# Will this change to a Trainium2 kernel pass its check?

The kernel runs 3 model parts in a row (pythia, phi, minicpm) on the 8 cores of one Trainium2 chip. It is written with Tile and Bass and kept as a source tree under src/, which a build step joins into one file. The check builds it, runs it in the instruction-level simulator with the race detector on, and compares the outputs with a reference. The source before the change passes.

## The change

~~~diff
--- a/src/minicpm/ffn.py
+++ b/src/minicpm/ffn.py
@@ -1,6 +1,7 @@
 from src.common.base import ACT, ALU, D, KD, P
 from src.common.exchange import Rows, all_to_all
 from src.common.norm import inverse_rms, sum_over
+from src.common.order import free_of
 from src.common.pe import GROUPS
 from src.common.reduce import group_sums
 from src.minicpm.config import B, BL, DOWN, EPS, GATE_UP, GW, HW, KT_F, REM
@@ -45,12 +46,15 @@
     for t in tiles:
         for rows, (a, w) in list(zip(GROUPS, COLUMNS))[-1 if part is REST else 0 :]:
             weights = GATE_UP.of(k.wg, t, 2)[:, :, a : a + w]
-            k.mm(_of_part(_gate_up_bank(k, rows)[:, :, 0:w], part), k.h2t[:, t, :], _of_part(weights, part))
+            inst = k.mm(_of_part(_gate_up_bank(k, rows)[:, :, 0:w], part), k.h2t[:, t, :], _of_part(weights, part))
+            free_of(k.tc, inst, k.parts_read, "they read other columns of the bank")
 def gated_activation(k, part):
     gu, gz = _gate_up_bank(k), _of_part(k.gz[:], part)
     gate, up = (_of_part(gu[:, j, :], part) for j in range(2))
-    k.act.activation(gz, gate, ACT.Silu, scale=k.r2[:])
-    return k.dve.scalar_tensor_tensor(_of_part(k.hid[:], part), up, k.r2[:], gz, ALU.mult, ALU.mult)
+    silu = k.act.activation(gz, gate, ACT.Silu, scale=k.r2[:])
+    product = k.dve.scalar_tensor_tensor(_of_part(k.hid[:], part), up, k.r2[:], gz, ALU.mult, ALU.mult)
+    k.parts_read += [silu, product]
+    return product
 def hid_transposes(k, part):
     banks = [k.whole16("hid", g) for g in range(4)]
     last, rest = GROUPS[3], slice(KT_F * B, KT_F * B + B)
@@ -103,8 +107,10 @@
     sum_of_squares(k)
     gate_up(k, (*range(0, 10, 2), *range(1, 10, 2)))
     rms_of_x2(k)
+    gate_up(k, range(10, KD, 2))
+    k.parts_read = []
     for part in PARTS:
-        gate_up_part(k, (*range(10, KD, 2), *range(11, KD, 2)), part)
+        gate_up_part(k, range(11, KD, 2), part)
         k.activated = gated_activation(k, part)
     for part in PARTS:
         hid_transposes(k, part)
~~~

## Review

The diff edits src/minicpm/ffn.py in gate_up_part, gated_activation and the main feed-forward function. This look opens the file from its first line to learn what PARTS, REST, _of_part and _gate_up_bank are.

~~~text
$ cat -n src/minicpm/ffn.py | sed -n '1,78p'
1	from src.common.base import ACT, ALU, D, KD, P
2	from src.common.exchange import Rows, all_to_all
3	from src.common.norm import inverse_rms, sum_over
4	from src.common.pe import GROUPS
5	from src.common.reduce import group_sums
6	from src.minicpm.config import B, BL, DOWN, EPS, GATE_UP, GW, HW, KT_F, REM
7	COLUMNS = ((0, 192), (192, 192), (384, 192), (576, 224))
8	REST = "rest"
9	PARTS = (REST, range(0, KT_F // 2), range(KT_F // 2, KT_F))
10	def _gate_up_bank(k, rows=slice(0, P)):
11	    return k.whole("gate_up")[rows, 0:448].rearrange("p (j n) -> p j n", j=2)
12	def clear_gate_slots(k):
13	    k.dve.memset(_gate_up_bank(k, slice(0, 96))[:, :, 192:224], 0.0)
14	def _x2t(k, half):
15	    return k.x2t[:, 10 * half : 10 * half + 10]
16	def load_silu_table(k):
17	    k.act.activation(k.gz[:, 0:1], k.mhalf[:, 0:1], ACT.Silu)
18	def square_x2(k):
19	    for half in range(2):
20	        k.act.activation(k.sq2[:, 10 * half : 10 * half + 10], _x2t(k, half), ACT.Square)
21	def apply_g_m(k):
22	    done = []
23	    for odd, lo, hi in ((0, 0, 2), (0, 2, 5), (1, 0, 5), (0, 5, 10), (1, 5, 10)):
24	        tiles = slice(2 * lo + odd, 2 * hi, 2)
25	        gain = k.gmt[:, tiles].unsqueeze(2).to_broadcast([P, hi - lo, B])
26	        done.append(k.mul("v", k.h2t[:, tiles, :], _x2t(k, odd)[:, lo:hi, :], gain))
27	    return done
28	def sum_of_squares(k):
29	    sum_over(k, k.sqs[:], k.sq2[:].rearrange("p t b -> p b t"))
30	def rms_of_x2(k):
31	    acc = k.whole("squares")[:, 0:1]
32	    for rows in GROUPS:
33	        k.mm(acc[rows, :], k.sqs[:], k.ones[:, 0:1], start=True)
34	    inverse_rms(k, k.r2[:], acc, D, EPS)
35	def gate_up(k, tiles):
36	    for t in tiles:
37	        for rows, (a, w) in zip(GROUPS, COLUMNS):
38	            out = _gate_up_bank(k, rows)[:, :, 0:w]
39	            k.mm(out, k.h2t[:, t, :], GATE_UP.of(k.wg, t, 2)[:, :, a : a + w], start=t == 0)
40	def _of_part(columns, part):
41	    if part is REST:
42	        return columns[..., KT_F * B :]
43	    return columns[..., 0 : KT_F * B].rearrange("q ... (p t) -> q ... p t", t=KT_F)[..., part.start : part.stop]
44	def gate_up_part(k, tiles, part):
45	    for t in tiles:
46	        for rows, (a, w) in list(zip(GROUPS, COLUMNS))[-1 if part is REST else 0 :]:
47	            weights = GATE_UP.of(k.wg, t, 2)[:, :, a : a + w]
48	            k.mm(_of_part(_gate_up_bank(k, rows)[:, :, 0:w], part), k.h2t[:, t, :], _of_part(weights, part))
49	def gated_activation(k, part):
50	    gu, gz = _gate_up_bank(k), _of_part(k.gz[:], part)
51	    gate, up = (_of_part(gu[:, j, :], part) for j in range(2))
52	    k.act.activation(gz, gate, ACT.Silu, scale=k.r2[:])
53	    return k.dve.scalar_tensor_tensor(_of_part(k.hid[:], part), up, k.r2[:], gz, ALU.mult, ALU.mult)
54	def hid_transposes(k, part):
55	    banks = [k.whole16("hid", g) for g in range(4)]
56	    last, rest = GROUPS[3], slice(KT_F * B, KT_F * B + B)
57	    if part is REST:
58	        k.tr(banks[3][0:REM, rest], k.hid[last, KT_F * B :], k.ident[last, last])
59	        k.copy_words("a", k.hidr[:], banks[3][0:REM, rest])
60	        return
61	    for t in part:
62	        for rows, bank in zip(GROUPS, banks):
63	            k.tr(bank[rows, B * t : B * t + B], k.hid[rows, t : KT_F * B : KT_F], k.ident[rows, rows])
64	    cols = slice(B * part.start, B * part.stop)
65	    for g, (rows, bank) in enumerate(zip(GROUPS, banks)):
66	        k.copy_words("va"[g % 2], k.hidt[rows].rearrange("p t b -> p (t b)")[:, cols], bank[rows, cols])
67	def down_bank(k, half):
68	    return k.whole("down", half)[:, 0:HW]
69	def residual(k):
70	    for half in range(2):
71	        for g, rows in enumerate(GROUPS):
72	            k.mm(down_bank(k, half)[rows, :], k.own[:, 2 * g + half, :], k.part[:], start=True)
73	def down(k):
74	    def tile_(hid, w, half, groups=range(4)):
75	        for g in groups:
76	            at = GW * (g - groups[0]) + HW * half
77	            k.mm(down_bank(k, half)[GROUPS[g], :], hid, w[:, at : at + HW])
78	    for hid, w in ((k.hidr[:], k.wdr[:]), *((k.hidt[:, t, :], DOWN.of(k.wd, t)) for t in range(KT_F - 1))):
~~~

The file shows that REST takes the columns from KT_F * B on and the ranges take interleaved ones below that, in one gate_up bank, and that each part's matmuls and reads name different columns. The diff imports free_of from src.common.order. Where is free_of defined and called, and where does parts_read appear?

~~~text
$ grep -rnE 'free_of|parts_read|def .*order|add_dep|remove_dep|nosync|desync' src
src/common/order.py:5:def free_of(tc, inst, others, reason):
src/common/exchange.py:4:from src.common.order import free_of, hold
src/common/exchange.py:54:        return free_of(self.tc, inst, self.triggers, "the arrivals cover the data")
~~~

The first look left open what the main feed-forward function does around the hunk at line 103. This look reads the rest of src/minicpm/ffn.py. What order do sum_of_squares, gate_up, rms_of_x2 and the parts have, and does anything read the gate_up bank later?

~~~text
$ cat -n src/minicpm/ffn.py | sed -n '78,135p'
78	    for hid, w in ((k.hidr[:], k.wdr[:]), *((k.hidt[:, t, :], DOWN.of(k.wd, t)) for t in range(KT_F - 1))):
79	        for half in range(2):
80	            tile_(hid, w, half)
81	    for half, letter in enumerate("va"):
82	        for n, groups in enumerate((range(2), range(2, 4))):
83	            tile_(k.hidt[:, KT_F - 1, :], k.wdl[n][:], half, groups)
84	        k.copy(letter, k.psend[:, HW * half : HW * half + HW], down_bank(k, half))
85	def send_shares(k):
86	    all_to_all(k, k.shares, k.psend[:], "R (g S i) f -> S (R i) (g f)", i=BL, g=len(GROUPS))
87	def sum_shares(k):
88	    for half, letter in enumerate("va"):
89	        acc = k.whole("out", half)[:, 0:HW]
90	        group_sums(k, acc, k.sel4[:], k.shares, HW * half)
91	        k.copy(letter, k.fin[:, HW * half : HW * half + HW], acc)
92	def send_out(k):
93	    rows = Rows.in_groups(k.fin[:], k.rows_of_out, BL)
94	    k.xch.all_to_root(k.xch.flow(), rows.pieces, [k.rows_of_out])
95	def store_out(k):
96	    for half, queue in enumerate((k.sp, k.act)):
97	        rows = slice(B // 2 * half, B // 2 * half + B // 2)
98	        k.xch.store(queue, k.out[rows, :], k.rows_of_out[rows, :])
99	def ffn(k):
100	    square_x2(k)
101	    k.x2_is_here, *_ = apply_g_m(k)
102	    yield
103	    sum_of_squares(k)
104	    gate_up(k, (*range(0, 10, 2), *range(1, 10, 2)))
105	    rms_of_x2(k)
106	    for part in PARTS:
107	        gate_up_part(k, (*range(10, KD, 2), *range(11, KD, 2)), part)
108	        k.activated = gated_activation(k, part)
109	    for part in PARTS:
110	        hid_transposes(k, part)
111	    down(k)
112	    send_shares(k)
113	    yield
114	    k.wait("shares")
115	    sum_shares(k)
116	    send_out(k)
117	    yield
118	    store_out(k)
119	    k.xch.settle()
120	    k.xch.close()
~~~

The grep over src/ showed free_of defined at src/common/order.py line 5, one caller at src/common/exchange.py line 54, and no parts_read before the change; ffn lines 99 to 110 gave the order of the parts, and no gate_up access after them was seen in lines 78 to 120. What does free_of take from the instruction, and when in Tile's life is it applied?

~~~text
$ cat -n src/common/order.py | sed -n '1,40p'
1	from concourse import mybir
2	def hold(tc, inst, after, reason):
3	    sync = mybir.DependencyInfo(mybir.DependencyClass.Sync, mybir.DependencyReason.DATA)
4	    tc.add_manual_dep(inst, after.ins.name, sync, reason=reason)
5	def free_of(tc, inst, others, reason):
6	    for other in others:
7	        tc.declare_no_dep(inst.ins, other.ins, reason=reason)
8	    return inst
~~~

free_of receives what k.mm and k.act.activation return, and k.whole gives the bank. Where are mm, tr, whole and the gate_up bank defined?

~~~text
$ grep -rnE 'def (mm|tr|whole|whole16|bank|inverse_rms|copy)\b|gate_up|GROUPS =|__slots__|KT_F =|clear_gate|"squares"' src
src/pythia/config.py:26:GROUPS = [(i, 0, FIRST) for i in range(NT)] + [(i, CUT, NCH - FIRST) for i in range(NT - 1)]
src/pythia/passes.py:15:GROUPS = ((0, 2), (2, 5), (5, 8))
src/common/norm.py:21:def inverse_rms(k, out, squares, width, eps):
src/common/base.py:11:GROUPS = [list(range(CORES))]
src/common/layer.py:22:    def mm(self, out, weights, moving, start=False, stop=True):
src/common/layer.py:24:    def tr(self, out, in_, ident=None):
src/common/layer.py:31:    def copy(self, letter, out, in_):
src/common/arena.py:67:    def bank(self, owner, purpose, at, shape, dtype):
src/common/arena.py:99:    def bank(self, purpose, shape, dtype=F32, at=None):
src/common/pe.py:2:GROUPS = [slice(32 * g, 32 * g + 32) for g in range(4)]
src/minicpm/mix.py:6:from src.minicpm.ffn import clear_gate_slots, load_silu_table, residual
src/minicpm/mix.py:70:    clear_gate_slots(k)
src/minicpm/config.py:17:KT_F = 6
src/minicpm/layer.py:8:from src.minicpm.loads import cache as cache_loads, gate_up, query_weights, rope_keys_of_all, vectors, w_o, w_q
src/minicpm/layer.py:21:    k.stream.run("minicpm_filled", gate_up(k, "filled"))
src/minicpm/layer.py:40:    def whole(self, purpose, at=None):
src/minicpm/layer.py:42:    def whole16(self, purpose, at=None):
src/minicpm/plan.py:116:    "gate_up": 1,
src/minicpm/plan.py:117:    "squares": 7,
src/minicpm/attention.py:8:from src.minicpm.loads import gate_up
src/minicpm/attention.py:80:    k.stream.run("minicpm_gate_up0", gate_up(k, "score"))
src/minicpm/attention.py:99:    k.stream.run("minicpm_gate_up1", gate_up(k, "more"))
src/minicpm/attention.py:111:    k.stream.run("minicpm_gate_up2", gate_up(k, "context"))
src/minicpm/ffn.py:10:def _gate_up_bank(k, rows=slice(0, P)):
src/minicpm/ffn.py:11:    return k.whole("gate_up")[rows, 0:448].rearrange("p (j n) -> p j n", j=2)
src/minicpm/ffn.py:12:def clear_gate_slots(k):
src/minicpm/ffn.py:13:    k.dve.memset(_gate_up_bank(k, slice(0, 96))[:, :, 192:224], 0.0)
src/minicpm/ffn.py:31:    acc = k.whole("squares")[:, 0:1]
src/minicpm/ffn.py:35:def gate_up(k, tiles):
src/minicpm/ffn.py:38:            out = _gate_up_bank(k, rows)[:, :, 0:w]
src/minicpm/ffn.py:44:def gate_up_part(k, tiles, part):
src/minicpm/ffn.py:48:            k.mm(_of_part(_gate_up_bank(k, rows)[:, :, 0:w], part), k.h2t[:, t, :], _of_part(weights, part))
src/minicpm/ffn.py:50:    gu, gz = _gate_up_bank(k), _of_part(k.gz[:], part)
src/minicpm/ffn.py:104:    gate_up(k, (*range(0, 10, 2), *range(1, 10, 2)))
src/minicpm/ffn.py:107:        gate_up_part(k, (*range(10, KD, 2), *range(11, KD, 2)), part)
src/minicpm/loads.py:25:def gate_up(k, stage):
~~~

free_of calls declare_no_dep on inst.ins for each earlier reader, after the matmul is built, so the change drops the waits of later matmuls for parts_read. Which lines of lib/concourse define declare_no_dep, and which text treats an engine reading a PSUM bank while the PE writes it?

~~~text
$ grep -rnE 'declare_no_dep|no_dep|[Bb]ank.*(collision|conflict|same|while|read|hazard)|(same|2KB|zero) (psum |PSUM )?(bank|region)' lib/concourse
(library or docs, not printed)
~~~

The change lets the PE write columns of the gate_up bank while another engine may read other columns of it. What do the pages under docs/ say about a PSUM bank read and written at the same time?

~~~text
$ grep -rnE '[Bb]ank.*(collision|conflict|same|while|concurrent|fatal|hazard|race)|(same|2KB) (psum |PSUM )?bank|declare_no_dep' docs
(library or docs, not printed)
~~~

The diff hands the result of k.mm to free_of and stores the results of k.act.activation; the grep placed mm at src/common/layer.py line 22. What does mm return, and how are its start and stop flags passed on?

~~~text
$ cat -n src/common/layer.py | sed -n '1,60p'
1	from src.common.arena import Scope
2	from src.common.base import ACT, ALU, F32, P
3	from src.common.constants import zeros
4	from src.common.exchange import Exchange
5	from src.common.pipeline import Handshake
6	from src.common.stream import Stream
7	class Core:
8	    def __init__(self, tc, arena):
9	        self.tc, self.nc, self.arena = tc, tc.nc, arena
10	        self.stream, self.xch, self.hands = Stream(tc), Exchange(tc, arena), Handshake(tc)
11	        self.shared = Scope(arena, "shared")
12	class Layer(Scope):
13	    def __init__(self, core, ins, out):
14	        super().__init__(core.arena, self.NAME, core.shared)
15	        self.tc, self.nc, self.ins, self.out = core.tc, core.nc, ins, out
16	        self.stream, self.xch, self.hands = core.stream, core.xch, core.hands
17	        nc = core.nc
18	        self.pe, self.act, self.dve, self.pool, self.sp = nc.tensor, nc.scalar, nc.vector, nc.gpsimd, nc.sync
19	        self.start()
20	    def start(self):
21	        pass
22	    def mm(self, out, weights, moving, start=False, stop=True):
23	        return self.pe.matmul(out, weights, moving, start=start, stop=stop, skip_group_check=True)
24	    def tr(self, out, in_, ident=None):
25	        return self.pe.transpose(out, in_, self.ident[:] if ident is None else ident)
26	    def idle(self, out, wait, moving=None):
27	        moving = zeros(self, out.shape[-1]) if moving is None else moving
28	        return [self.mm(out, zeros(self, P), moving, start=True) for _ in range(self.WARM[wait])]
29	    def engine(self, letter):
30	        return {"v": self.dve, "a": self.act, "p": self.pool}[letter]
31	    def copy(self, letter, out, in_):
32	        engine = self.engine(letter)
33	        return (engine.copy if letter == "a" else engine.tensor_copy)(out=out, in_=in_)
34	    def copy_words(self, letter, out, in_):
35	        return self.copy(letter, out.bitcast(F32), in_.bitcast(F32))
36	    def add(self, letter, out, in0, in1):
37	        return self.engine(letter).tensor_tensor(out=out, in0=in0, in1=in1, op=ALU.add)
38	    def mul(self, letter, out, in0, in1):
39	        return self.engine(letter).tensor_tensor(out=out, in0=in0, in1=in1, op=ALU.mult)
40	    def affine(self, letter, out, in_, gain, bias=None):
41	        if letter == "a":
42	            if bias is None:
43	                return self.act.mul(out, in_, gain)
44	            return self.act.activation(out=out, in_=in_, func=ACT.Identity, scale=gain, bias=bias)
45	        add = {} if bias is None else {"op1": ALU.add}
46	        return self.engine(letter).tensor_scalar(out=out, in0=in_, scalar1=gain, scalar2=bias, op0=ALU.mult, **add)
47	    def gelu(self, out, in_, bias):
48	        return self.act.activation(out=out, in_=in_, func=ACT.Gelu_apprx_tanh, bias=bias, scale=1.0)
~~~

layer.py lines 22 and 23 showed that mm returns the PE instruction with start False and stop True by default. The grep in docs/ pointed to trainium-docs/memories/02-psum.md line 206 for the conflict rule and line 189 for the error. Does that rule reach a PE write and a read of other bytes of one bank and quadrant, and are there exceptions?

~~~text
$ cat -n docs/trainium-docs/memories/02-psum.md | sed -n '160,220p'
(library or docs, not printed)
~~~

The grep in lib/ gave declare_no_dep at tile_rust.pyi line 707, einsum.py line 600 on written bits, and no conflict check. The grep in docs/ pointed to programming-models/02-tile.md lines 303 and 327, on which waits Tile sets within a PSUM tensor and which a declare_no_dep removes. Does a removal after the matmul is built take effect, or is it refused?

~~~text
$ cat -n docs/trainium-docs/programming-models/02-tile.md | sed -n '296,332p'
(library or docs, not printed)
~~~

The conflict rule matters only if the gate_up tile is one bank for all the parts. The grep over src/ gave whole at src/minicpm/layer.py line 40 and "gate_up": 1 at src/minicpm/plan.py line 116. What does whole return for gate_up, a PSUM bank of one tile or something else?

~~~text
$ cat -n src/minicpm/layer.py | sed -n '14,60p'
14	def cache(k):
15	    k.stream.run("minicpm_cache", cache_loads(k, 0, 1))
16	def more_cache(k):
17	    k.stream.run("minicpm_more_cache", [*rope_keys_of_all(k), *cache_loads(k, 2)], k.xch.last_send)
18	def early(k):
19	    k.stream.run("minicpm_early", [w_o(k)])
20	def filled(k):
21	    k.stream.run("minicpm_filled", gate_up(k, "filled"))
22	class MiniCPM(Layer):
23	    NAME = "minicpm"
24	    TILES, BANKS, SHARDS, WARM = plan.TILES, plan.BANKS, config.SHARDS, config.WARM
25	    FLOWS = config.FLOWS
26	    STAGES = {
27	        "hand": hand, "fetch": fetch, "cache": cache, "more_cache": more_cache, "prepare": prepare,
28	        "early": early, "filled": filled, "turn": turn_x, "ask": ask, "absorb": absorb, "keys": keys, "score": score,
29	        "more": more,
30	        "context": context_stage, "mix": mix, "x2": x2, "ffn": ffn,
31	    }
32	    def start(self):
33	        self.banks = [self.bank("whole", [P, BANK], at=n) for n in range(8)]
34	        self.banks16 = [b[:].bitcast(BF16) for b in self.banks]
35	    def receives(self):
36	        self.qrecv, self.kvrecv, self.shares = (self.inbox[0:B, cols] for cols in (QUERIES, LATENT, slice(None)))
37	        self.mrecv = self.inbox[:, MIXED]
38	        self.rows_of_out = self.nc.dram_tensor("minicpm_rows", [B, D], BF16)[:, :]
39	        return [self.inbox[:], self.x2t[:], self.rows_of_out]
40	    def whole(self, purpose, at=None):
41	        return self.banks[self.bank_number(purpose, at)][:]
42	    def whole16(self, purpose, at=None):
43	        return self.banks16[self.bank_number(purpose, at)]
44	    def wait(self, name, moving=None):
45	        return self.idle(self.whole("wait", name), name, moving)
~~~

The grep gave the line "gate_up": 1 at src/minicpm/plan.py line 116 beside "squares": 7 at line 117. Is this table one of PSUM bank numbers, and does another purpose share bank 1 with gate_up?

~~~text
$ cat -n src/minicpm/plan.py | sed -n '88,135p'
88	    "psend": held([P, GW], "ffn"),
89	    "fin": held([P, GW], "ffn"),
90	}
91	BANKS = {
92	    "whole": (0, 1, 2, 3, 4, 5, 6, 7),
93	    "wait": {"queries": 3, "mix": 2, "x2": 0, "shares": 7},
94	    "x": (0, 1),
95	    "rows": 0,
96	    "rms": 2,
97	    "w_uk": (1, 2),
98	    "new": 1,
99	    "queries": 2,
100	    "turned": 0,
101	    "absorbed": (0, 1),
102	    "rope": 3,
103	    "keys": (0, 2),
104	    "staging": (((2, 3), (2, 3)), ((2, 3), (0, 1)), ((4, 5), (6, 7)), ((4, 5), (6, 7))),
105	    "position": (6, 7),
106	    "columns": 5,
107	    "received": (3, 0, 1),
108	    "scores": ((0, 1, 2, 3), (4, 5, 6, 7)),
109	    "weights": {(0, 0): (0, 1), (0, 2): (2, 3), (1, 0): (1, 3), (1, 2): (4, 5), (1, 3): (1, 3)},
110	    "context": (0, 2),
111	    "reciprocals": (2, 6),
112	    "heads": (0, 1, 2),
113	    "mix": (0, 1, 3, 4, 7),
114	    "w_o": (2, 6),
115	    "x2": (3, 4),
116	    "gate_up": 1,
117	    "squares": 7,
118	    "hid": (0, 1, 3, 4),
119	    "down": (2, 6),
120	    "out": (0, 1),
121	}
~~~

The plan lines showed gate_up is bank 1, and bank 1 is also listed under hid and out; src/minicpm/layer.py lines 33 and 41 make it one tile of the whole bank. The docs pages said that simultaneous PE writes and other engines' reads conflict per bank and quadrant even at disjoint columns, and that the detector checks this. The question for the run: does the removed wait raise such a conflict?

## Verdict

1. The change runs the even tiles from 10 before the parts and declares each later part matmul free of the activation and product of earlier parts.
2. Before, the parts' matmuls and reads all used gate_up, bank 1 (plan.py line 116), one tile (layer.py lines 33, 41). The Tile page says that Tile orders accesses to one bank within a PSUM tensor, other than a pair of matmuls or PE transposes, so a part's matmuls waited for the previous part's reads.
3. Now free_of (order.py lines 5 to 8) removes these pairs. After the REST matmuls, the PE goes on to range(0, 3) while Silu and the product read bank 1 on the scalar and vector engines. The lines read show no other wait on those readers.
4. Byte overlap is closed: _of_part (ffn.py lines 40 to 43) gives REST columns from 192 on and the ranges disjoint interleaved ones. Accumulation is closed: only t == 0 starts (line 39), and each column still gets every tile once before its read.
5. Bank conflict weighs most. The reads span all 128 partitions (line 50), the matmuls write the quadrants of GROUPS, so bank and quadrant are shared. The PSUM page says that unordered accesses of two engines there are reported whatever their bytes. This likely fires.
6. Open: hid also names bank 1 (plan.py line 118), and its transposes could lose waits on the same readers; declare_no_dep itself was not read, but a refusal is unlikely. Both weigh less than step 5.

Forecast: data race.

## The check

~~~text
tile_stack_pythia_phi_minicpm.py: 47 modules, 2998 lines
E   concourse.bass_interp.WorkerRaceCondition: Worker process crashed during simulation: 1 (exit code 1), 2 (exit code 1), 3 (exit code 1), 4 (exit code 1), 5 (exit code 1), 6 (exit code 1), 7 (exit code 1), 8 (exit code 1)
E   Worker 1 raised bass_rust.PsumBankConflict: PSUM bank conflict (core 0): Activation READ(minicpm_whole_b1_101) and the earlier PE WRITE(minicpm_whole_b1_101) both use PSUM bank 1, partitions 0-31, and nothing orders them: the earlier instruction is PE instruction #4219 and engine Activation is only synchronized with PE instructions through #4209. Two engines may not access one 2048-byte PSUM bank within the same 32-partition quadrant at the same time, reads included and whether or not their bytes overlap (here partitions 0-31 on PE and 0-127 on Activation): the bank is one single-ported RAM per partition and the hardware does not arbitrate. On trn2 the NEFF runs to completion and NRT reports TRAINIUM_NC_ERROR_TYPE_PSUM_COLLISION (NRT_EXEC_COMPLETED_WITH_ERR, code 1004), a colliding read can return corrupted data and a colliding Activation or DVE write is mostly dropped; measured for every pairing of a PE write, an Activation read or write and a DVE read or write in one block, clean across quadrants and across banks. Order the two with a semaphore wait, or put them on different ba
E   Prior Instruction I-10024 :  PE Matmult out=[dt.float32@minicpm_whole_b1_101_set:[[512, 32], [224, 2], [6, 32], [1, 3]]] in=[dt.bfloat16@minicpm_wg4_8839_set+1600:[[6400, 128], [3200, 2], [6, 32], [1, 3]], dt.bfloat16@minicpm_h2t_9934_set+416:[[640, 128], [1, 32]]] start_tensor_calc=False stop_tensor_calc=True tile_size=(128, 32) tile_position=(0, 0) ldweights=False  layer=timed_kernel
E   Current Instruction I-10017 : ACT Activation wait:S[Pool_88]>=129 out=[dt.float32@minicpm_gz_9244_set+192:[[224, 128], [1, 32]]] in=[dt.float32@minicpm_whole_b1_101_set+192:[[512, 128], [1, 32]], 0, dt.float32@minicpm_r2_9989_set:[[1, 128], [1, 1]], 0] func=ActivationFunctionType.Silu  update:S[Activation_88]++1 layer=timed_kernel
E   Prior WRITE AP: PhysicalAccessPattern(ap=[[512, 32], [224, 2], [6, 32], [1, 3]], offset=0, dtype=dt.float32, dynamic_ap_info=None, memref='minicpm_whole_b1_101', memsetref='minicpm_whole_b1_101_set', shape_register=None, bass_ap=None)
E   Current READ AP: PhysicalAccessPattern(ap=[[512, 128], [1, 32]], offset=192, dtype=dt.float32, dynamic_ap_info=None, memref='minicpm_whole_b1_101', memsetref='minicpm_whole_b1_101_set', shape_register=None, bass_ap=None)
E   Prior Instruction Traceback:
E     File "test_sim_stack_pythia_phi_minicpm.py", line 1161, in test_tile_stack_pythia_phi_minicpm
E       _rtest()
E     File "test_sim_stack_pythia_phi_minicpm.py", line 867, in test_tile_stack_pythia_phi_minicpm
E       _ret = tile_stack_pythia_phi_minicpm_kernel(tc, ins, outs)
E     File "src/main.py:34, in tile_stack_pythia_phi_minicpm_kernel
E       common_program__run(tc, LAYERS, TIMELINE, ins, outs)
E     File "src/common/program.py:35, in common_program__run
E       common_program__Program(ctx, tc, layers, timeline, ins, outs).run()
E     File "src/common/program.py:25, in run
E       pieces[stage] = next(pieces[stage], None) or pieces[stage]
E     File "src/minicpm/ffn.py:113, in minicpm_ffn__ffn
E       minicpm_ffn__gate_up_part(k, range(11, common_base__KD, 2), part)
E     File "src/minicpm/ffn.py:49, in minicpm_ffn__gate_up_part
E       inst = k.mm(minicpm_ffn___of_part(minicpm_ffn___gate_up_bank(k, rows)[:, :, 0:w], part), k.h2t[:, t, :], minicpm_ffn___of_part(weights, part))
E     File "src/common/layer.py:23, in mm
E       return self.pe.matmul(out, weights, moving, start=start, stop=stop, skip_group_check=True)
E   Current Instruction Traceback:
E     File "test_sim_stack_pythia_phi_minicpm.py", line 1161, in test_tile_stack_pythia_phi_minicpm
E       _rtest()
E     File "test_sim_stack_pythia_phi_minicpm.py", line 867, in test_tile_stack_pythia_phi_minicpm
E       _ret = tile_stack_pythia_phi_minicpm_kernel(tc, ins, outs)
E     File "src/main.py:34, in tile_stack_pythia_phi_minicpm_kernel
E       common_program__run(tc, LAYERS, TIMELINE, ins, outs)
E     File "src/common/program.py:35, in common_program__run
E       common_program__Program(ctx, tc, layers, timeline, ins, outs).run()
E     File "src/common/program.py:25, in run
E       pieces[stage] = next(pieces[stage], None) or pieces[stage]
E     File "src/minicpm/ffn.py:114, in minicpm_ffn__ffn
E       k.activated = minicpm_ffn__gated_activation(k, part)
E     File "src/minicpm/ffn.py:54, in minicpm_ffn__gated_activation
E       silu = k.act.activation(gz, gate, common_base__ACT.Silu, scale=k.r2[:])
E   (The other workers' errors are in this exception's `raised`, and on stderr.)
1 failed
~~~

## Finding the cause

The run answered the question: the detector raised PsumBankConflict on bank 1 between the REST Silu and a matmul of range(0, 3), tile 13 (h2t offset 416, 32 per tile). It names the pair that the removed waits leave unordered. Does the kernel pass when Tile keeps these waits and the even tiles still run ahead of the parts?

The message names the Silu of REST (ffn.py line 54, offset 192, partitions 0-127) against a PE matmul of the next part (line 49, offset 0, partitions 0-31), both in bank 1. Its output steps [6, 32], [1, 3] from offset 0 are those of range(0, 3). The scalar engine is synchronized with PE instructions through #4209, the matmul is #4219. Tile would have made the matmul wait for the Silu, but the free_of call added after it declares both Silu and product in parts_read no dependency. The columns differ, yet the message calls the bank a single-ported RAM per partition and counts a conflict within a quadrant whether or not the bytes overlap, so disjoint columns do not excuse the missing order. Hoisting the even tiles has no share in this: gate_up runs on the PE before the first Silu.

~~~diff
--- a/src/minicpm/ffn.py
+++ b/src/minicpm/ffn.py
@@ -1,7 +1,6 @@
 from src.common.base import ACT, ALU, D, KD, P
 from src.common.exchange import Rows, all_to_all
 from src.common.norm import inverse_rms, sum_over
-from src.common.order import free_of
 from src.common.pe import GROUPS
 from src.common.reduce import group_sums
 from src.minicpm.config import B, BL, DOWN, EPS, GATE_UP, GW, HW, KT_F, REM
@@ -46,15 +45,12 @@
     for t in tiles:
         for rows, (a, w) in list(zip(GROUPS, COLUMNS))[-1 if part is REST else 0 :]:
             weights = GATE_UP.of(k.wg, t, 2)[:, :, a : a + w]
-            inst = k.mm(_of_part(_gate_up_bank(k, rows)[:, :, 0:w], part), k.h2t[:, t, :], _of_part(weights, part))
-            free_of(k.tc, inst, k.parts_read, "they read other columns of the bank")
+            k.mm(_of_part(_gate_up_bank(k, rows)[:, :, 0:w], part), k.h2t[:, t, :], _of_part(weights, part))
 def gated_activation(k, part):
     gu, gz = _gate_up_bank(k), _of_part(k.gz[:], part)
     gate, up = (_of_part(gu[:, j, :], part) for j in range(2))
-    silu = k.act.activation(gz, gate, ACT.Silu, scale=k.r2[:])
-    product = k.dve.scalar_tensor_tensor(_of_part(k.hid[:], part), up, k.r2[:], gz, ALU.mult, ALU.mult)
-    k.parts_read += [silu, product]
-    return product
+    k.act.activation(gz, gate, ACT.Silu, scale=k.r2[:])
+    return k.dve.scalar_tensor_tensor(_of_part(k.hid[:], part), up, k.r2[:], gz, ALU.mult, ALU.mult)
 def hid_transposes(k, part):
     banks = [k.whole16("hid", g) for g in range(4)]
     last, rest = GROUPS[3], slice(KT_F * B, KT_F * B + B)
@@ -108,7 +104,6 @@
     gate_up(k, (*range(0, 10, 2), *range(1, 10, 2)))
     rms_of_x2(k)
     gate_up(k, range(10, KD, 2))
-    k.parts_read = []
     for part in PARTS:
         gate_up_part(k, range(11, KD, 2), part)
         k.activated = gated_activation(k, part)
~~~

The check likely passes: Tile again orders each part's matmuls after the earlier part's reads of bank 1, and the even tiles from 10 still run ahead of all parts. The sums keep every tile once per column, so the values likely stay within tolerance.

~~~text
tile_stack_pythia_phi_minicpm.py: 47 modules, 2993 lines
Relative error of output 0 in the simulator: 3.905e-03
Relative error of output 1 in the simulator: 5.840e-03
Relative error of output 2 in the simulator: 7.451e-03
1 passed
~~~

The fix was run again with one part left out at a time (lines of the changed kernel):
- src/minicpm/ffn.py:4: not needed, the check passes without it.
- src/minicpm/ffn.py:49: needed; without it: E   AttributeError: shared has no parts_read
- src/minicpm/ffn.py:54: needed; without it: E   AttributeError: shared has no parts_read
- src/minicpm/ffn.py:111: not needed, the check passes without it.

What is left of the fix, which passes:

~~~diff
--- a/src/minicpm/ffn.py
+++ b/src/minicpm/ffn.py
@@ -46,15 +46,12 @@
     for t in tiles:
         for rows, (a, w) in list(zip(GROUPS, COLUMNS))[-1 if part is REST else 0 :]:
             weights = GATE_UP.of(k.wg, t, 2)[:, :, a : a + w]
-            inst = k.mm(_of_part(_gate_up_bank(k, rows)[:, :, 0:w], part), k.h2t[:, t, :], _of_part(weights, part))
-            free_of(k.tc, inst, k.parts_read, "they read other columns of the bank")
+            k.mm(_of_part(_gate_up_bank(k, rows)[:, :, 0:w], part), k.h2t[:, t, :], _of_part(weights, part))
 def gated_activation(k, part):
     gu, gz = _gate_up_bank(k), _of_part(k.gz[:], part)
     gate, up = (_of_part(gu[:, j, :], part) for j in range(2))
-    silu = k.act.activation(gz, gate, ACT.Silu, scale=k.r2[:])
-    product = k.dve.scalar_tensor_tensor(_of_part(k.hid[:], part), up, k.r2[:], gz, ALU.mult, ALU.mult)
-    k.parts_read += [silu, product]
-    return product
+    k.act.activation(gz, gate, ACT.Silu, scale=k.r2[:])
+    return k.dve.scalar_tensor_tensor(_of_part(k.hid[:], part), up, k.r2[:], gz, ALU.mult, ALU.mult)
 def hid_transposes(k, part):
     banks = [k.whole16("hid", g) for g in range(4)]
     last, rest = GROUPS[3], slice(KT_F * B, KT_F * B + B)
~~~

## Why

In src/minicpm/ffn.py, gate_up_part called free_of on each part matmul against the Silu and product of earlier parts, all of which access tile minicpm_whole_b1_101, bank 1. The run raised PsumBankConflict: nothing ordered the REST Silu's read at offset 192, partitions 0-127, and the next part's PE matmul write at offset 0, partitions 0-31; the message counts this whether or not bytes overlap. With the free_of calls removed and the even tiles still hoisted, the check passed, so the hoist alone does not fail. The runs do not isolate the Silu's share from the product's, since both were declared free together. In these runs, part matmuls writing other columns of the bank than the earlier parts' reads passed with Tile's ordering left in place, and failed once it was declared away.

Read before the verdict: src/minicpm/ffn.py:1-78, src/minicpm/ffn.py:78-135, src/common/order.py:1-40, src/common/layer.py:1-60, docs/trainium-docs/memories/02-psum.md:160-220, docs/trainium-docs/programming-models/02-tile.md:296-332, src/minicpm/layer.py:14-60, src/minicpm/plan.py:88-135.
